# Will this change to a Trainium2 kernel pass its check?

The kernel runs 3 model parts in a row (pe, gru, lumina) on the 8 cores of one Trainium2 chip. It is written with Tile and Bass and kept as a source tree under src/, which a build step joins into one file. The check builds it, runs it in the instruction-level simulator with the race detector on, and compares the outputs with a reference. The source before the change passes.

## The change

~~~diff
--- a/src/gru/layer.py
+++ b/src/gru/layer.py
@@ -27,5 +27,5 @@
     steps.run(k, g, entry.spread, entry.last, between)
     tables.use(k, tables.ATTENTION)
     late = output.rows(k, g, 4, 2, 0, [(k.dve, g.mul_n[5])], sb.g_y1[:, 1])
-    return g, late, lambda: output.rows(k, g, 0, 4, 2, [(k.act, g.sig_z[5])], sb.g_y1[:, 0])
+    return g, late, lambda: output.rows(k, g, 0, 4, 3, [], sb.g_y1[:, 0])
 
--- a/src/gru/plan.py
+++ b/src/gru/plan.py
@@ -5,20 +5,20 @@
 ROWS = (
     ("g_w_in", W0, (P, 6, 2304), BF, "down", "gru"),
     ("g_w_back", W0 + 27648, (P, 6, 2304), BF, "down", "gru"),
-    ("g_w_o", W0 + 55296, (P, 6, 768), BF, "down", "gru_out"),
+    ("g_w_o", W0 + 55296, (P, 6, 768), BF, "down", "l_wo"),
     ("g_h", G0, (P, 2, 192), F32, "down", "gru"),
     ("g_hb", G0 + 1536, (P, 192), BF, "down", "gru"),
     ("g_hT", G0 + 1920, (P, 6, 7, 32), BF, "down", "gru_out"),
     ("g_xT", G0 + 4608, (P, 6, 6, 32), BF, "down", "gru_out"),
     ("g_b_in", G0 + 6912, (1, 2304), BF, "down", "gru"),
-    ("g_b_o", G0 + 11520, (1, 768), BF, "down", "gru_out"),
+    ("g_b_o", G0 + 11520, (1, 768), BF, "down", "l_wo"),
     ("g_r", A0 + 25856, (P, 192), F32, "gru", "gru"),
     ("g_z", A0 + 26624, (P, 192), F32, "gru", "gru"),
     ("g_xn", A0 + 34688, (P, 2, 192), F32, "gru", "gru"),
     ("g_u", A0 + 28160, (P, 192), F32, "gru", "gru"),
     ("g_t", A0 + 28928, (P, 192), F32, "gru", "gru"),
     ("g_n", A0 + 29696, (P, 192), F32, "gru", "gru"),
-    ("g_hC", A0 + 33536, (P, 6, 6, 16), BF, "gru", "gru_out"),
-    ("g_y1", A0 + 30464, (P, 2, 768), BF, "gru", "l_in"),
+    ("g_hC", A0 + 33536, (P, 6, 6, 16), BF, "gru", "l_wo"),
+    ("g_y1", A0 + 30464, (P, 2, 768), BF, "gru", "l_wo"),
 )
 
--- a/src/lumina/layer.py
+++ b/src/lumina/layer.py
@@ -1,7 +1,7 @@
 from src.common import tables
 from src.common.warm import warm
 from src.lumina import attention, enter, load, mlp, mod, output, project
-BANK_SPARE = 7
+BANK_SPARE = 2
 def prefetch_early(k):
     for key, out, in_ in load.projection_weights(k):
         k.stream.push(key, out, in_, [(k.pe, k.up_done[7])])
@@ -14,8 +14,7 @@
         self.batch, self.mark = enter.load_angles(k), None
     def make(self, k):
         self.mark = enter.tables(k, self.batch)
-def heads(k, angles):
-    ones = enter.blank(k)
+def heads(k, angles, ones):
     warm(k, BANK_SPARE, 8)
     h = enter.spread(k, mod.gains(k))
     turns, v = project.run(k, h, angles, ones)
--- a/src/lumina/mlp.py
+++ b/src/lumina/mlp.py
@@ -23,7 +23,7 @@
         k.dve.after(k.act, silu[j])
         hid[j] = k.dve.mark(nc.vector.tensor_mul(sb.l_hid[:, j], sb.l_sg[:, j % 2], up))
     return hid
-def run(k, x2_mark, sent):
+def run(k, x2_mark):
     nc, sb = k.nc, k.sb
     hid = hidden(k)
     k.stream.wait(k.pe, "l_down")
@@ -35,7 +35,7 @@
         for j in range(HC):
             k.pe.after(k.dve, hid[j])
             inst = nc.tensor.matmul(ps, lhsT=sb.l_w_down[:, j, m * P : (m + 1) * P], rhs=sb.l_hid[:, j], start=(j == 0), stop=(j == HC - 1))
-        spreads.append(reduce.spread(k, m, ps, k.pe.mark(inst), sent))
+        spreads.append(reduce.spread(k, m, ps, k.pe.mark(inst)))
     reduce.exchange(k, "ff", spreads, "h2")
     ff, mark = reduce.total(k, "ff", BANK_SUM, [])
     gate = mod.vector(k, GATE_M, 0, KC).unsqueeze(2).broadcast_to([P, KC, OWN])
--- a/src/lumina/output.py
+++ b/src/lumina/output.py
@@ -18,7 +18,7 @@
             k.pe.after(*spreads[m - 4])
         nc.tensor.matmul(ps, lhsT=sb.l_w_o[:, 0, cols], rhs=sb.l_mix[:, 0], start=True, stop=False)
         mark = k.pe.mark(nc.tensor.matmul(ps, lhsT=sb.l_w_o[0:64, 1, cols], rhs=sb.l_mix[0:64, 1], start=False, stop=True))
-        spreads.append(reduce.spread(k, m, ps, mark, 0))
+        spreads.append(reduce.spread(k, m, ps, mark))
     reduce.exchange(k, "att", spreads, "nall")
 def finish(k, x_mark):
     nc, sb = k.nc, k.sb
--- a/src/lumina/plan.py
+++ b/src/lumina/plan.py
@@ -58,12 +58,10 @@
     ("l_y", V0 + 29696, (P, 12, 32), BF, "l_down", "end"),
     ("l_yn", V0 + 30464, (32, 1536), BF, "l_down", "end"),
 )
-HEADS_USE = (
-    "k_mats", "k_eps", "k_minus", "v_cols", "l_mod", "l_g1", "l_g2", "l_nall", "l_hT", "l_cosT", "l_sinT",
-    "l_sq", "l_rs", "l_ln", "l_qg", "l_t1", "l_t2", "l_qa", "l_ka", "l_va", "l_PT", "l_lnr", "l_rl", "l_m2", "l_mix", "l_send", "l_recv", "l_w_qkv",
-    "l_w_o", "l_w_gate", "l_w_up", "l_w_down",
+MIDDLE_USE = (
+    "k_mats", "k_eps", "pe_y0", "g_w_o", "g_hC", "g_b_o", "g_y1", "l_mod", "l_g2", "l_recv", "l_x2", "l_xT", "l_x2b", "l_c", "l_sq2", "l_rstd",
+    "l_h2", "l_h2all",
 )
-MIDDLE_USE = ("k_mats", "k_eps", "l_mod", "l_g2", "l_recv", "l_x2", "l_xT", "l_x2b", "l_c", "l_sq2", "l_rstd", "l_h2", "l_h2all")
 TAIL_USE = (
     "k_mats", "l_mod", "l_recv", "l_x2", "l_h2all", "l_w_gate", "l_w_up", "l_w_down", "l_sg", "l_hid", "l_send", "l_c2", "l_y", "l_yn",
 )
--- a/src/lumina/reduce.py
+++ b/src/lumina/reduce.py
@@ -1,14 +1,14 @@
 from src.lumina.config import KC, OWN
-def spread(k, m, ps, mark, free):
+def spread(k, m, ps, mark):
     dst, src = k.sb.l_send[:, :, m], ps.rearrange("p (s t) -> p s t", t=OWN)
     line, copy = ((k.act, k.nc.scalar.copy), (k.dve, k.nc.vector.tensor_copy))[m % 2]
     line.after(k.pe, mark)
-    k.x.departed(line, free)
+    k.x.departed(line, k.send_free)
     return line, line.mark(copy(dst, src))
 def exchange(k, key, spreads, behind):
     for line, mark in spreads[-2:]:
         k.pool.after(line, mark)
-    k.x.scatter(key, k.sb.l_recv[:, :, :], k.sb.l_send[:, :, :, :].rearrange("p s m t -> p s (m t)"), (k.pool, behind))
+    k.send_free = k.x.scatter(key, k.sb.l_recv[:, :, :], k.sb.l_send[:, :, :, :].rearrange("p s m t -> p s (m t)"), (k.pool, behind))
 def total(k, key, bank, free):
     ps = k.sb.bank(bank)[:, 0 : KC * OWN]
     k.x.arrived(k.pe, key)
--- a/src/main.py
+++ b/src/main.py
@@ -16,7 +16,7 @@
         self.pe, self.act, self.dve = Line(tc, nc.tensor, "pe"), Line(tc, nc.scalar, "act"), Line(tc, nc.vector, "dve")
         self.pool, self.sp = Line(tc, nc.gpsimd, "pool"), Line(tc, nc.sync, "sp")
         self.stream, self.x = Stream(tc, self.sp), Exchange(tc, nc)
-        self.up_done = {}
+        self.up_done, self.send_free = {}, 0
         self.sb = Arena(tc.nc, [*consts.ROWS, *vectors.ROWS, *pe_plan.ROWS, *gru_plan.ROWS, *lumina_plan.ROWS])
         consts.name_matrices(self.sb)
 def input_shard_spec():
--- a/src/pe/plan.py
+++ b/src/pe/plan.py
@@ -40,7 +40,7 @@
     ("pe_h2", A0 + 15360, (P, 8, 160), BF, "wo", "up"),
     ("pe_rstd", A0 + 17920, (P, 2, 160), F32, "wo", "wo"),
     ("pe_hid", A0 + 29184, (P, 32, 160), BF, "up", "down"),
-    ("pe_y0", A0 + 19200, (P, 8, 160), BF, "down", "gru_out"),
+    ("pe_y0", A0 + 19200, (P, 8, 160), BF, "down", "l_wo"),
     ("pe_y0n", A0 + 21760, (P, 2, 1024), BF, "down", "gru_out"),
 )
 
--- a/src/schedule.py
+++ b/src/schedule.py
@@ -18,26 +18,28 @@
         angles = lumina.Angles(k)
         g, late, early = gru.run(k, entry)
         x = enter.norm_and_send(k, g, late)
+        ones = enter.blank(k)
         wide, narrow = mlp.rows(k, y)
+        k.pe.after(k.dve, narrow)
+        angles.make(k)
         k.x.arrived(k.pool, "nall")
         y0.send(k, 0, 128, sb.pe_y0n[:, 0], (k.act, wide))
         y0.send(k, 128, 32, sb.pe_y0n[0:32, 1], (k.dve, narrow))
+        lumina.prefetch_late(k)
+        lumina.heads(k, angles.mark, ones)
+        y0.arrived(k, k.sp)
+    with passage(k, "middle", plan.MIDDLE_USE, (y1,)):
         y1.send(k, 64, 32, sb.g_y1[0:32, 1], (k.act, late))
-        y1.send(k, 0, 64, sb.g_y1[0:64, 0], (k.act, early()))
-        angles.make(k)
-    with passage(k, "heads", plan.HEADS_USE, (y0, y1)):
-        lumina.prefetch_late(k)
-        lumina.heads(k, angles.mark)
+        first = early()
+        y1.send(k, 0, 64, sb.g_y1[0:64, 0], (k.act, first))
+        k.pe.after(k.act, first)
+        x2 = lumina.middle(k, x)
         y1.arrived(k, k.sp)
-        y0.arrived(k, k.sp)
-    y1.store(k, k.outs[1], 6, 0)
-    with passage(k, "middle", plan.MIDDLE_USE):
-        x2 = lumina.middle(k, x)
-        sent = k.x.sent
         k.x.arrived(k.sp, "h2")
     y0.store(k, k.outs[0], 10, 0)
+    y1.store(k, k.outs[1], 6, 0)
     with passage(k, "tail", plan.TAIL_USE, (y2,)):
-        rows = mlp_of_lumina.run(k, x2, sent)
+        rows = mlp_of_lumina.run(k, x2)
         y2.send(k, 0, 32, sb.l_yn[:, :], *rows)
         k.x.departed(k.pool, k.x.sent)
         y2.arrived(k, k.sp)
~~~

## Review

The diff moves y1.send, early() and y0.arrived between passages in src/schedule.py and merges the heads passage into the one before it. This look is to find out what the order of sends, waits, stores and passages was before the change, and which use lists bound each passage.

~~~text
$ cat -n src/schedule.py | sed -n '1,60p'
1	from concourse import mybir
2	from src.common.results import Rows
3	from src.common.sections import passage, trunk
4	from src.gru import layer as gru
5	from src.lumina import enter, plan
6	from src.lumina import layer as lumina
7	from src.lumina import mlp as mlp_of_lumina
8	from src.pe import layer as pe
9	from src.pe import mlp
10	def run(k):
11	    with k.tc.manual_schedule(engines={mybir.EngineType.SP}):
12	        stages(k)
13	def stages(k):
14	    sb = k.sb
15	    y0, y1, y2 = Rows(k, "y0", 160, 1024), Rows(k, "y1", 96, 768), Rows(k, "y2", 32, 1536)
16	    with trunk(k, "trunk"):
17	        y, entry = pe.run(k)
18	        angles = lumina.Angles(k)
19	        g, late, early = gru.run(k, entry)
20	        x = enter.norm_and_send(k, g, late)
21	        wide, narrow = mlp.rows(k, y)
22	        k.x.arrived(k.pool, "nall")
23	        y0.send(k, 0, 128, sb.pe_y0n[:, 0], (k.act, wide))
24	        y0.send(k, 128, 32, sb.pe_y0n[0:32, 1], (k.dve, narrow))
25	        y1.send(k, 64, 32, sb.g_y1[0:32, 1], (k.act, late))
26	        y1.send(k, 0, 64, sb.g_y1[0:64, 0], (k.act, early()))
27	        angles.make(k)
28	    with passage(k, "heads", plan.HEADS_USE, (y0, y1)):
29	        lumina.prefetch_late(k)
30	        lumina.heads(k, angles.mark)
31	        y1.arrived(k, k.sp)
32	        y0.arrived(k, k.sp)
33	    y1.store(k, k.outs[1], 6, 0)
34	    with passage(k, "middle", plan.MIDDLE_USE):
35	        x2 = lumina.middle(k, x)
36	        sent = k.x.sent
37	        k.x.arrived(k.sp, "h2")
38	    y0.store(k, k.outs[0], 10, 0)
39	    with passage(k, "tail", plan.TAIL_USE, (y2,)):
40	        rows = mlp_of_lumina.run(k, x2, sent)
41	        y2.send(k, 0, 32, sb.l_yn[:, :], *rows)
42	        k.x.departed(k.pool, k.x.sent)
43	        y2.arrived(k, k.sp)
44	    y2.store(k, k.outs[2], 2, 0)
~~~

src/schedule.py lines 25 to 33 put both y1 sends in the trunk and y1.arrived before the y1 store; the diff moves them past heads, and src/lumina/reduce.py trades its free argument for k.send_free. This look is to find out where departed, arrived, scatter, send and early-row functions are defined, who calls them, and how banks and passages are named.

~~~text
$ grep -rnE 'departed|arrived|scatter|\.send\(|class Rows|def (passage|trunk|rows|bank|warm|blank)\b|BANK[A-Z_]* =|bank\(|warm\(|send_free|def tail|self\.sent' src
src/pe/first.py:8:def blank(k):
src/pe/norm.py:16:def rows(k, s, t):
src/pe/norm.py:33:    warm(k, spare, idle)
src/pe/output.py:4:BANKS = (0, 1, 2, 3)
src/pe/output.py:5:BANKS_NORM = (4, 5)
src/pe/output.py:28:        k.x.arrived(k.pe, f"mix{j}")
src/pe/output.py:34:        ps = sb.bank(BANKS[m % 4])[:, 0:OWN]
src/pe/layer.py:42:    warm(k, 5, 12)
src/pe/layer.py:44:    k.x.arrived(k.sp, "mix2")
src/pe/layer.py:53:            warm(k, 6, 4)
src/pe/layer.py:56:            warm(k, 6, 4)
src/pe/layer.py:59:    act, x2_mark = mlp.up(k, h2, (mod.BANK, mod.send(k, k.mod, h2)))
src/pe/layer.py:62:        k.x.departed(line, k.x.sent)
src/pe/mlp.py:6:BANKS = (0, 1, 2, 3, 6, 7, 4, 5)
src/pe/mlp.py:7:BANKS_ROWS = (4, 7)
src/pe/mlp.py:14:        ps = sb.bank(BANKS[j % 8])[:, 0:OWN]
src/pe/mlp.py:32:        ps = sb.bank(BANKS[m % 4])[:, 0:OWN]
src/pe/mlp.py:50:def rows(k, y):
src/pe/project.py:4:BANK_Q, BANK_K, BANKS_TURN, BANK_V, BANK_SPARE = 2, 3, (4, 5), 6, 7
src/pe/project.py:9:    ps, pv = sb.bank(BANK_Q), sb.bank(BANK_K)[:, 0:P]
src/pe/project.py:39:        ps = sb.bank(bank)[:, 0:n]
src/pe/project.py:44:    ps = sb.bank(BANK_V)[:, 0:n]
src/pe/project.py:58:            k.nc.scalar.activation(out=k.sb.pe_qb[:, which, 0:n], in_=k.sb.bank(bank)[:, 0:n], func=ACT.Identity, bias=k.sb.v_cqk[:, which : which + 1], scale=1.0)
src/pe/project.py:75:    ps = sb.bank(BANK_V)[:, 0:n].rearrange("p (t f) -> p t f", f=P)
src/pe/attention.py:5:BANKS_MAX, BANKS_SCORE, BANKS_OUT = (0, 2), (4, 5), (6, 7)
src/pe/attention.py:41:    s.weighed[j, h, t] = softmax.value_unit(k, sb.bank(BANKS_OUT[h])[:, 0:n], sb.pe_va[:, t, h * P : h * P + P], probs[:, t, 0:n], s.scored[job, t], t == 0, t == TILES - 1)
src/pe/attention.py:48:    k.act.chain(softmax.log(k, sb.pe_ln[mine, 0:n], sb.bank(BANKS_OUT[h])[sums, 0:n]))
src/pe/attention.py:54:    src = sb.bank(BANKS_OUT[h])[mine, 0:n].rearrange("p (c w) -> p c w", w=each)
src/pe/attention.py:60:        k.x.scatter(f"mix{j}", sb.pe_mixall[:, :, own : own + each], sb.pe_mix[:, :, own : own + each])
src/gru/output.py:3:def rows(k, g, first, steps, bank, free, out):
src/gru/output.py:6:    ps = sb.bank(bank, 2)[0:n]
src/gru/state.py:3:BANK_A, BANK_B = 5, 6
src/gru/steps.py:5:BANKS_A, BANKS_B, BANK_SPARE = (0, 1), (2, 3), 7
src/gru/steps.py:28:    products(k, sb.g_xT[:, :, s], sb.g_w_in, "r", sb.bank(BANKS_A[s % 2]), True, sb.g_b_in[:, :])
src/gru/steps.py:32:    return products(k, sb.g_xT[:, :, s], sb.g_w_in, "z n", sb.bank(BANKS_B[s % 2]), True, sb.g_b_in[:, :])
src/gru/steps.py:37:    g.copied[s] = k.act.mark(k.nc.scalar.copy(sb.g_xn[:, s % 2], sb.bank(BANKS_B[s % 2])[:, EACH : 2 * EACH]))
src/gru/steps.py:42:    first = products(k, h, sb.g_w_back, "r n", sb.bank(BANKS_A[s % 2]), False)
src/gru/steps.py:44:    return first, products(k, h, sb.g_w_back, "z", sb.bank(BANKS_B[s % 2]), False)
src/gru/steps.py:47:    a, b = sb.bank(BANKS_A[s % 2]), sb.bank(BANKS_B[s % 2])
src/gru/steps.py:89:            warm(k, BANK_SPARE, 9)
(116 lines in all)
~~~

The listing stopped at 40 of 116 lines; it gave output.rows in src/gru/output.py line 6 taking two banks from its bank argument, so early now takes 3 and 4, but showed no departed body. The diff also replaces a sent count with send_free, so what do scatter, departed and arrived in the imported common exchange count?

~~~text
$ cat -n src/common/exchange.py | sed -n '1,80p'
1	class Exchange:
2	    def __init__(self, tc, nc):
3	        self.tc, self.nc = tc, nc
4	        self.left, self.sent = tc.alloc_semaphore("exchange_left"), 0
5	        self.came = {}
6	    def send(self, key, dst, src, behind=None, **pattern):
7	        if behind:
8	            self.arrived(*behind)
9	        sem = self.tc.alloc_semaphore(f"came_{key}")
10	        self.nc.gpsimd.remote_dma_broadcast_einops(dst, src, sem, self.left, **pattern)
11	        self.sent += self.nc.gpsimd.remote_dma_broadcast_local_sem_inc
12	        self.came[key] = (sem, 16)
13	        return self.sent
14	    def gather(self, key, dst, src, behind=None):
15	        return self.send(key, dst, src, behind, repeat="R p f -> S p R f")
16	    def scatter(self, key, dst, src, behind=None):
17	        return self.send(key, dst, src, behind, rearrange="R p S f -> S p R f")
18	    def arrived(self, line, key):
19	        sem, value = self.came[key]
20	        if line.seen.get(key, 0) < value:
21	            line.e.wait_ge(sem, value)
22	            line.seen[key] = value
23	    def departed(self, line, sent):
24	        if line.seen.get("left", 0) < sent:
25	            line.e.wait_ge(self.left, sent)
26	            line.seen["left"] = sent
~~~

The first grep also left the bank map of src/lumina unseen, and early now writes banks 3 and 4 while the heads warm moves to bank 2. Which banks do the files of src/lumina take, and where do they call scatter, departed and arrived?

~~~text
$ grep -rnE 'BANK|bank\(|scatter|departed|arrived|send_free|\.sent|warm\(|def ' src/lumina
src/lumina/reduce.py:2:def spread(k, m, ps, mark, free):
src/lumina/reduce.py:6:    k.x.departed(line, free)
src/lumina/reduce.py:8:def exchange(k, key, spreads, behind):
src/lumina/reduce.py:11:    k.x.scatter(key, k.sb.l_recv[:, :, :], k.sb.l_send[:, :, :, :].rearrange("p s m t -> p s (m t)"), (k.pool, behind))
src/lumina/reduce.py:12:def total(k, key, bank, free):
src/lumina/reduce.py:13:    ps = k.sb.bank(bank)[:, 0 : KC * OWN]
src/lumina/reduce.py:14:    k.x.arrived(k.pe, key)
src/lumina/output.py:6:BANKS, BANK_SUM, BANKS_NORM, BANK_SPARE = (0, 1, 2, 6), 7, (3, 4), 5
src/lumina/output.py:7:def partials(k, mixed):
src/lumina/output.py:15:        ps = sb.bank(BANKS[m % 4])[:, 0:TOKENS]
src/lumina/output.py:23:def finish(k, x_mark):
src/lumina/output.py:25:    warm(k, BANK_SPARE, 20)
src/lumina/output.py:26:    att, mark = reduce.total(k, "att", BANK_SUM, [])
src/lumina/output.py:37:        sb.k_eps[:, 1:2], BANKS_NORM, sb.l_h2[:, :, :], sb.l_g2[:, :], mod.vector(k, SHIFT_M, 0, KC), lambda i: warm(k, BANK_SPARE, (3, 5)[i]),
src/lumina/output.py:41:    warm(k, BANK_SPARE, 16)
src/lumina/layer.py:4:BANK_SPARE = 7
src/lumina/layer.py:5:def prefetch_early(k):
src/lumina/layer.py:8:def prefetch_late(k):
src/lumina/layer.py:9:    k.x.arrived(k.sp, "nall")
src/lumina/layer.py:13:    def __init__(self, k):
src/lumina/layer.py:15:    def make(self, k):
src/lumina/layer.py:17:def heads(k, angles):
src/lumina/layer.py:19:    warm(k, BANK_SPARE, 8)
src/lumina/layer.py:23:def middle(k, x):
src/lumina/mlp.py:4:BANKS_GATE, BANKS_UP, BANKS_DOWN, BANK_SUM, BANKS_ROWS = (0, 2), (1, 6), (3, 4, 5, 7), 0, (1, 2)
src/lumina/mlp.py:5:def hidden(k):
src/lumina/mlp.py:8:    k.x.arrived(k.pe, "h2")
src/lumina/mlp.py:12:        gate, up = sb.bank(BANKS_GATE[j % 2])[:, 0:TOKENS], sb.bank(BANKS_UP[j % 2])[:, 0:TOKENS]
src/lumina/mlp.py:26:def run(k, x2_mark, sent):
src/lumina/mlp.py:32:        ps = sb.bank(BANKS_DOWN[m % 4])[:, 0:TOKENS]
src/lumina/mlp.py:40:    ff, mark = reduce.total(k, "ff", BANK_SUM, [])
src/lumina/mlp.py:46:    low, high = (sb.bank_bf(b)[0:32] for b in BANKS_ROWS)
src/lumina/project.py:4:BANKS_MEAN, BANKS_V = (3, 4, 5), (6, 7)
src/lumina/project.py:6:def packs(sb):
src/lumina/project.py:13:def product(k, i, h):
src/lumina/project.py:15:    ps = sb.bank(i)[:, 0:TOKENS]
src/lumina/project.py:24:def head_norm(k, i, raw, square, gain):
src/lumina/project.py:26:    ms = sb.bank(BANKS_MEAN[i])[:, 0:TOKENS]
src/lumina/project.py:29:    m = norm.root(k, BANKS_MEAN[i], TOKENS, mean, 1, sb.k_eps[:, 1:2], sb.l_ln[:, i], sb.l_rs[:, i])
src/lumina/project.py:32:    return k.dve.mark(nc.vector.scalar_tensor_tensor(out=sb.l_qg[:, i], in0=sb.bank(i)[:, 0:TOKENS], scalar=vectors.col(k, gain), in1=sb.l_rs[:, i], op0=ALU.mult, op1=ALU.mult))
(79 lines in all)
~~~

src/common/exchange.py lines 4, 11 and 24 show one count shared by scatter and gather sends, so send_free could be reached by increments of a later send; src/lumina/output.py line 6 names banks 0, 1, 2, 6, 7, 3, 4 and 5 for the functions of that file, against early's 3 and 4. Is the h2 send ordered after att departures, and what uses those banks?

~~~text
$ cat -n src/lumina/output.py | sed -n '1,50p'
1	from src.common import norm
2	from src.common.names import ALU, P
3	from src.common.warm import warm
4	from src.lumina import mod, reduce
5	from src.lumina.config import GATE_A, KC, OWN, SHIFT_M, TOKENS, WIDTH, XC
6	BANKS, BANK_SUM, BANKS_NORM, BANK_SPARE = (0, 1, 2, 6), 7, (3, 4), 5
7	def partials(k, mixed):
8	    nc, sb = k.nc, k.sb
9	    spreads = []
10	    for h in range(3):
11	        k.pe.after(k.dve, mixed[h])
12	    for i in range(2):
13	        k.stream.wait(k.pe, f"l_w_o{i}")
14	    for m in range(KC):
15	        ps = sb.bank(BANKS[m % 4])[:, 0:TOKENS]
16	        cols = slice(m * P, (m + 1) * P)
17	        if m >= 4:
18	            k.pe.after(*spreads[m - 4])
19	        nc.tensor.matmul(ps, lhsT=sb.l_w_o[:, 0, cols], rhs=sb.l_mix[:, 0], start=True, stop=False)
20	        mark = k.pe.mark(nc.tensor.matmul(ps, lhsT=sb.l_w_o[0:64, 1, cols], rhs=sb.l_mix[0:64, 1], start=False, stop=True))
21	        spreads.append(reduce.spread(k, m, ps, mark, 0))
22	    reduce.exchange(k, "att", spreads, "nall")
23	def finish(k, x_mark):
24	    nc, sb = k.nc, k.sb
25	    warm(k, BANK_SPARE, 20)
26	    att, mark = reduce.total(k, "att", BANK_SUM, [])
27	    gate = mod.vector(k, GATE_A, 0, KC).unsqueeze(2).broadcast_to([P, KC, OWN])
28	    k.dve.after(k.pe, mark)
29	    k.dve.chain(nc.vector.tensor_mul(sb.l_x2[:, :, :], att, gate))
30	    twice = sb.l_xT[:, :, :].rearrange("p c t -> p (c t)").unsqueeze(1).broadcast_to([P, 2, XC * OWN])
31	    x2 = sb.l_x2[:, :, :].rearrange("p (two c) t -> p two (c t)", two=2)
32	    k.dve.after(k.act, x_mark)
33	    k.dve.mark(nc.vector.tensor_tensor(out=sb.l_x2b[:, :, :].rearrange("p (two c) t -> p two (c t)", two=2), in0=x2, in1=twice, op=ALU.add))
34	    x2_mark = k.dve.mark(nc.vector.tensor_tensor(out=x2, in0=x2, in1=twice, op=ALU.add))
35	    h2 = norm.short_norm(
36	        k, x2_mark, sb.l_x2[:, :, :], sb.l_x2b[:, :, :], sb.l_c[:, :, :], sb.l_sq2[:, :, :], sb.l_rstd[:, 1], sb.l_rstd[:, 0], KC, OWN, WIDTH,
37	        sb.k_eps[:, 1:2], BANKS_NORM, sb.l_h2[:, :, :], sb.l_g2[:, :], mod.vector(k, SHIFT_M, 0, KC), lambda i: warm(k, BANK_SPARE, (3, 5)[i]),
38	    )
39	    k.pool.after(k.dve, h2)
40	    k.x.gather("h2", sb.l_h2all[:, :, :, :].rearrange("p r c t -> p r (c t)"), sb.l_h2[:, :, :].rearrange("p c t -> p (c t)"), (k.pool, "att"))
41	    warm(k, BANK_SPARE, 16)
42	    return x2_mark
~~~

The diff ends the heads passage, moves y1's sends and arrival into the middle passage and moves y1's store, which stands outside the passages, behind middle; the code of Rows has not been printed. Where are Rows.send, Rows.arrived, Rows.store, passage and trunk defined, and what semaphores and guards do they carry?

~~~text
$ grep -rnE '.*' src/common/results.py
1:from src.common.names import BF, CORES
2:RUN = 2048
3:class Rows:
4:    def __init__(self, k, name, rows, width):
5:        self.name, self.pieces = name, []
6:        self.buf = k.nc.dram_tensor(f"rows_{name}", [CORES, rows, width], BF)
7:        self.got = k.tc.alloc_semaphore(f"got_{name}")
8:    def send(self, k, at, n, src, *ready):
9:        key = f"{self.name}_{at}"
10:        for line, mark in ready:
11:            k.pool.after(line, mark)
12:        k.x.send(key, self.buf[:, at : at + n, :], src, repeat="R p f -> S R p f")
13:        self.pieces.append(key)
14:    def arrived(self, k, line):
15:        for key in self.pieces:
16:            k.x.arrived(line, key)
17:        line.e.clobber_nop([line.e.lower_ap(self.buf[:, :, :])])
18:        line.e.nop().then_inc(self.got, 1)
19:    def store(self, k, out, blocks, first):
20:        n = CORES * 16
21:        dst = out[first * n : (first + blocks) * n, :].rearrange("(i c b) d -> i c (b d)", c=CORES, b=16)
22:        src = self.buf[:, 16 * first : 16 * (first + blocks), :].rearrange("c (i b) d -> i c (b d)", b=16)
23:        for i in range(blocks):
24:            k.nc.sync.dma_start(out=dst[i], in_=src[i], cond=k.pid < 1, max_dma_last_dim=RUN)
~~~

src/schedule.py line 3 imports passage and trunk from the common sections file, and the diff merges the heads passage into trunk and enlarges MIDDLE_USE. What does a use list decide, and what barrier or release happens when a passage begins or ends?

~~~text
$ cat -n src/common/sections.py | sed -n '1,60p'
1	from contextlib import contextmanager
2	def trunk(k, name):
3	    return k.tc.tile_critical(name=name)
4	@contextmanager
5	def passage(k, name, uses, rows=()):
6	    fin = k.tc.alloc_semaphore(f"fin_{name}")
7	    lines = (k.pe, k.act, k.dve, k.pool, k.sp)
8	    done = {(fin, len(lines)): k.sb.whole(uses)}
9	    done |= {(r.got, 1): [r.buf[:, :, :]] for r in rows}
10	    with k.tc.tile_critical(name=name, done=done):
11	        yield
12	        for line in lines:
13	            line.after(line, line.n)
14	            line.e.nop().then_inc(fin, 1)
~~~

Results and sections showed Rows.send passing through the shared left count with no behind key, and passages ending with fin increments. Hazards: y1 increments reaching send_free for att, early's banks 3 and 4, bank reuse within the longer trunk, y0.buf without done, extended tiles. How does the chip documentation order departures and judge an early wait?

~~~text
$ grep -rnE 'local_sem|remote_dma|semaphore race|[Rr]ace detector|tile_critical|out of order|in any order' docs
(library or docs, not printed)
~~~

The matches in docs named 02-tile.md lines 118 to 140 on critical sections and a remote_dma docstring, and did not show the order of departures. That order decides whether y1's increments of exchange_left can satisfy the tail's wait for att. What does the library say of local_sem increments and of waits that several increments can reach?

~~~text
$ grep -rnE 'local_sem.*(order|race|finish|any|before|after|increment|wait)|different increments|ambiguous.*(semaphore|wait)|[Ss]emaphore.?[Rr]ace|remote_dma.*(order|race|in flight|queue)' lib/concourse
(library or docs, not printed)
~~~

The search showed no statement on departure order, but pointed to lib/concourse/race_detector.pyi line 42, where SemaphoreRace is declared. The hazard is the tail's wait for att on exchange_left with y1_64, y1_0 and h2 issued after att on the same count. How do the lines about that class describe when a wait is a race?

~~~text
$ cat -n lib/concourse/race_detector.pyi | sed -n '1,75p'
(library or docs, not printed)
~~~

The printed stub lines declare SemaphoreRace as a RaceCondition and gave no rule for when a wait is one. Still open is whether S_att in send_free may be waited for while later sends add to exchange_left. What do the docs say about several transfers in flight on one semaphore and a wait for a count below their total?

~~~text
$ grep -rnE 'SemaphoreRace|(same|one|shared) semaphore|intermediate (value|count)|partial (count|wait|sum)|(below|less than) (the|their) total|in flight.*semaphore|semaphore.*in flight' docs
(library or docs, not printed)
~~~

The docs pointed to 05-dma-engines.md line 152: with two DMAs in flight on one semaphore, a wait for the first's count can pass on the second's early increments. Besides that hazard, the diff keeps g_y1, g_hC, g_w_o and pe_y0 to l_wo. Which Lumina tiles and first stages lie over their A0 and G0 or W0 offsets?

~~~text
$ cat -n src/lumina/plan.py | sed -n '1,60p'
1	from src.common.names import BF, F32, P
2	from src.pe.plan import A0
3	W0 = 68608
4	V0 = 4096
5	L0, L1 = A0, A0 + 29184 + 18048
6	ROWS = (
7	    ("l_w_qkv", W0, (P, 12, 576), BF, "down", "l_qkv"),
8	    ("l_w_o", W0 + 13824, (P, 2, 1536), BF, "down", "l_wo"),
9	    ("l_w_mod0", A0 + 29184, (P, 12, 640), BF, "wo", "wo"),
10	    ("l_w_mod3", A0 + 44544, (P, 12, 128), BF, "wo", "wo"),
11	    ("l_w_mod1", 4096, (P, 12, 256), BF, "att", "wo"),
12	    ("l_w_mod2", A0 + 20736, (P, 12, 128), BF, "wo", "wo"),
13	    ("l_w_gate", W0 + 47616, (P, 12, 512), BF, "gru", "l_ff"),
14	    ("l_w_up", W0 + 59904, (P, 12, 512), BF, "gru", "l_ff"),
15	    ("l_w_down", W0 + 72192, (P, 4, 1536), BF, "gru", "l_down"),
16	    ("l_silu", 3264, (P, 12), BF, "start", "wo"),
17	    ("l_modown", 3296, (P, 9), F32, "start", "gru"),
18	    ("l_mod", 3360, (P, 8, 9), F32, "start", "end"),
19	    ("l_g1", 3648, (P, 12), F32, "start", "end"),
20	    ("l_g2", 3712, (P, 12), F32, "start", "end"),
21	    ("l_th", 3776, (P, 12), F32, "start", "gru"),
22	    ("l_c0", 3872, (P, 12), F32, "start", "gru"),
23	    ("l_n", L0, (P, 768), BF, "l_in", "l_in"),
24	    ("l_nT", L0 + 1536, (P, 6, 32), BF, "l_in", "l_in"),
25	    ("l_nall", L0 + 7680, (P, 8, 6, 32), BF, "up", "l_in"),
26	    ("l_xT", L1, (P, 6, 32), BF, "l_in", "l_wo"),
27	    ("l_angx", W0 + 84480, (P, 8, 2, 32, 2), BF, "gru", "l_in"),
28	    ("l_angn", W0 + 86528, (P, 2, 2, 32), BF, "gru", "l_in"),
29	    ("l_cosT", W0 + 86784, (P, 256), BF, "gru", "l_qkv"),
30	    ("l_sinT", W0 + 87296, (P, 256), BF, "gru", "l_qkv"),
31	    ("l_recv", V0, (P, 8, 384), BF, "l_in", "l_down"),
32	    ("l_h2all", V0 + 6144, (P, 8, 12, 32), BF, "l_in", "l_ff"),
33	    ("l_hT", V0 + 12288, (P, 12, 256), BF, "l_in", "l_qkv"),
34	    ("l_sq", V0 + 18432, (P, 3, 256), BF, "l_qkv", "l_qkv"),
35	    ("l_rs", V0 + 19968, (P, 3, 256), F32, "l_qkv", "l_qkv"),
36	    ("l_ln", V0 + 23040, (P, 3, 256), F32, "l_qkv", "l_qkv"),
37	    ("l_qg", V0 + 26112, (P, 3, 256), BF, "l_qkv", "l_qkv"),
38	    ("l_t1", V0 + 27648, (P, 3, 256), BF, "l_qkv", "l_qkv"),
39	    ("l_t2", V0 + 29184, (P, 3, 256), BF, "l_qkv", "l_qkv"),
40	    ("l_qa", V0 + 30720, (P, 3, 256), BF, "l_in", "l_att"),
41	    ("l_ka", V0 + 32256, (P, 3, 256), BF, "l_in", "l_att"),
42	    ("l_va", V0 + 33792, (P, 2, 3, 128), BF, "l_in", "l_att"),
43	    ("l_PT", V0 + 35328, (P, 3, 2, 256), BF, "l_att", "l_att"),
44	    ("l_lnr", V0 + 38400, (P, 2, 256), F32, "l_att", "l_att"),
45	    ("l_rl", V0 + 40448, (P, 2, 256), F32, "l_att", "l_att"),
46	    ("l_m2", V0 + 42496, (P, 6), BF, "l_att", "l_att"),
47	    ("l_mix", V0 + 42528, (P, 2, 256), BF, "l_att", "l_wo"),
48	    ("l_send", V0 + 43552, (P, 8, 12, 32), BF, "l_wo", "l_down"),
49	    ("l_x2", V0 + 18432, (P, 12, 32), F32, "l_wo", "l_down"),
50	    ("l_x2b", V0 + 19968, (P, 12, 32), BF, "l_wo", "l_wo"),
51	    ("l_c", V0 + 20736, (P, 12, 32), F32, "l_wo", "l_wo"),
52	    ("l_sq2", V0 + 22272, (P, 12, 32), BF, "l_wo", "l_wo"),
53	    ("l_rstd", V0 + 23040, (P, 2, 32), F32, "l_wo", "l_wo"),
54	    ("l_h2", V0 + 23296, (P, 12, 32), BF, "l_wo", "l_wo"),
55	    ("l_hid", V0 + 24064, (P, 4, 256), BF, "l_ff", "l_down"),
56	    ("l_sg", V0 + 26112, (P, 2, 256), F32, "l_ff", "l_ff"),
57	    ("l_c2", V0 + 28160, (P, 12, 32), F32, "l_down", "l_down"),
58	    ("l_y", V0 + 29696, (P, 12, 32), BF, "l_down", "end"),
59	    ("l_yn", V0 + 30464, (32, 1536), BF, "l_down", "end"),
60	)
~~~

src/lumina/plan.py gives V0 as 4096 but the lines showed no values of A0, G0 or the GRU's W0, so the overlap question was not answered and stays open. Of the hazards named, the partial wait on exchange_left is the one that read lines make fire. Does the check report that wait?

## Verdict

1. The change sends y1_64 and y1_0 after the att scatter, and the tail's ff spreads wait for send_free, the count returned by that scatter, instead of the sent count taken after the h2 gather.
2. src/common/exchange.py lines 4, 10, 11 and 24-26 put scatter, gather and Rows.send on one semaphore, exchange_left, with one running total. Before, the waited count covered the sends issued through h2.
3. Now y1_64, y1_0 and h2 follow att on that semaphore before the ff spread. src/common/results.py line 12 gives the y1 sends no behind key. src/lumina/output.py line 40 puts h2 behind att's arrival, which is a wait on came_att, not on departure.
4. So increments of y1 or h2 can bring exchange_left to send_free while att or y0 is still counting; 05-dma-engines.md line 152 describes this for two DMAs in flight on one semaphore. The arrival of h2 likely implies remote delivery of att, but no line read ties that to the local increments. This weighs most: likely a semaphore race.
5. Banks: early takes 3 and 4, and its act mark precedes lumina.middle, whose norm uses 3 and 4 (src/lumina/output.py line 6). In the heads, src/lumina/output.py lines 10-11 make PE wait for the DVE marks in mixed; whether these cover all of the heads' readers of 3 to 5 was not traced: open.
6. Open too: addresses of g_w_o, g_hC, g_y1 and pe_y0 against Lumina tiles, y1's departure before reuse, and y0.buf without done.

Forecast: semaphore race.

## The check

~~~text
tile_stack_pe_gru_lumina.py: 44 modules, 1729 lines
E   concourse.bass_interp.WorkerRaceCondition: Worker process crashed during simulation: 1 (exit code 1), 2 (exit code 1), 3 (exit code 1), 4 (exit code 1), 5 (exit code 1), 6 (exit code 1), 7 (exit code 1), 8 (exit code 1)
E   Worker 1 raised bass_rust.SemaphoreRace: Activation (I-4119) waits for semaphore $112 exchange_left >= 128, which can be met by Pool (I-3448) (incremented it to 80), Pool (I-3488) (incremented it to 96), Pool (I-3490) (incremented it to 112), Pool (I-3813) (incremented it to 128) and also by Pool (I-3813) (incremented it to 128), Pool (I-3820) (incremented it to 144), Pool (I-3844) (incremented it to 160), Pool (I-3933) (incremented it to 176): on hardware the wait may pass after either.
E   (The other workers' errors are in this exception's `raised`, and on stderr.)
1 failed
~~~

## Finding the cause

The check answered yes: Activation I-4119 waits for exchange_left at 128, and Pool increments up to 144, 160 and 176 can also meet it. One possible cure is to raise send_free to the total after the h2 send. Where in the whole of src/ is send_free set or read, and who else waits or sends on exchange_left?

~~~text
$ grep -rnE 'send_free|departed\(|x\.sent|self\.sent|x\.(gather|scatter|send)\(' src
src/main.py:19:        self.up_done, self.send_free = {}, 0
src/pe/layer.py:62:        k.x.departed(line, k.x.sent)
src/pe/attention.py:60:        k.x.scatter(f"mix{j}", sb.pe_mixall[:, :, own : own + each], sb.pe_mix[:, :, own : own + each])
src/schedule.py:44:        k.x.departed(k.pool, k.x.sent)
src/common/results.py:12:        k.x.send(key, self.buf[:, at : at + n, :], src, repeat="R p f -> S R p f")
src/common/exchange.py:4:        self.left, self.sent = tc.alloc_semaphore("exchange_left"), 0
src/common/exchange.py:11:        self.sent += self.nc.gpsimd.remote_dma_broadcast_local_sem_inc
src/common/exchange.py:13:        return self.sent
src/common/exchange.py:23:    def departed(self, line, sent):
src/lumina/reduce.py:6:    k.x.departed(line, k.send_free)
src/lumina/reduce.py:11:    k.send_free = k.x.scatter(key, k.sb.l_recv[:, :, :], k.sb.l_send[:, :, :, :].rearrange("p s m t -> p s (m t)"), (k.pool, behind))
src/lumina/output.py:40:    k.x.gather("h2", sb.l_h2all[:, :, :, :].rearrange("p r c t -> p r (c t)"), sb.l_h2[:, :, :].rearrange("p c t -> p (c t)"), (k.pool, "att"))
src/lumina/mod.py:37:    k.x.gather("mod", sb.l_mod[:, :, :], sb.l_modown[:, :])
src/lumina/enter.py:34:    k.x.gather("nall", sb.l_nall[:, :, :, :].rearrange("p r c t -> p r (c t)"), sb.l_nT[:, :, :].rearrange("p c t -> p (c t)"), (k.pool, "mod"))
~~~

The grep gave the whole list: send_free is set in src/main.py line 19 and src/lumina/reduce.py line 11 and read in reduce.py line 6; the h2 gather in src/lumina/output.py line 40 drops its returned total. Does keeping that total in send_free make the wait unambiguous, and does the check then pass?

The message names Activation I-4119, which waits for exchange_left >= 128 and can be met by increments to 128 or by later ones to 144, 160 and 176. The wait is k.x.departed in src/lumina/reduce.py line 6. send_free is what the att scatter returned in line 11. After that scatter the changed src/schedule.py sends y1_64 and y1_0, and src/lumina/output.py line 40 gathers h2, each adding to the same semaphore, likely the increments to 144, 160 and 176. The ff spreads come later, so any of these can lift the count to 128 before an earlier send has left. The diff's replacement of sent, taken after h2, by the att count in send_free set it off.

~~~diff
--- a/src/lumina/output.py
+++ b/src/lumina/output.py
@@ -37,7 +37,7 @@
         sb.k_eps[:, 1:2], BANKS_NORM, sb.l_h2[:, :, :], sb.l_g2[:, :], mod.vector(k, SHIFT_M, 0, KC), lambda i: warm(k, BANK_SPARE, (3, 5)[i]),
     )
     k.pool.after(k.dve, h2)
-    k.x.gather("h2", sb.l_h2all[:, :, :, :].rearrange("p r c t -> p r (c t)"), sb.l_h2[:, :, :].rearrange("p c t -> p (c t)"), (k.pool, "att"))
+    k.send_free = k.x.gather("h2", sb.l_h2all[:, :, :, :].rearrange("p r c t -> p r (c t)"), sb.l_h2[:, :, :].rearrange("p c t -> p (c t)"), (k.pool, "att"))
     warm(k, BANK_SPARE, 16)
     return x2_mark
 
~~~

The ff spreads likely wait for exchange_left >= 176, the total of the sends issued by then, so no later increment can stand in for an earlier one. The semaphore race should be gone and the check likely passes; bank order and tile placement remain less certain, since their deciding lines were not read.

~~~text
tile_stack_pe_gru_lumina.py: 44 modules, 1729 lines
Relative error of output 0 in the simulator: 2.944e-03
Relative error of output 1 in the simulator: 3.911e-03
Relative error of output 2 in the simulator: 4.379e-03
1 passed
~~~

## Why

In the changed kernel, `reduce.spread` (src/lumina/reduce.py line 6) made the ff copies into `l_send` wait for `send_free`, the total returned by the att scatter. Rows sends, scatters and gathers share `exchange_left` (src/common/exchange.py), and y1_64, y1_0 and the h2 gather followed att on it before that wait. The check raised SemaphoreRace: Activation's wait for 128 could be met by Pool increments up to 128, or by a set including 144, 160 and 176. Storing the h2 gather's total in `send_free` (src/lumina/output.py line 40) made the check pass. The runs do not separate y1's share from h2's.

In these runs, the ff wait on `exchange_left` failed at the total taken at the att scatter, with further sends between it and the wait, and held at the total taken after the h2 gather.

Read before the verdict: src/schedule.py:1-60, src/common/exchange.py:1-80, src/lumina/output.py:1-50, src/common/sections.py:1-60, lib/concourse/race_detector.pyi:1-75, src/lumina/plan.py:1-60.
